# Will this change to a Trainium2 kernel pass its check?

The kernel runs 3 model parts in a row (persimmon, moonl, qwen317) on the 8 cores of one Trainium2 chip. It is written with Tile and Bass and kept as a source tree under src/, which a build step joins into one file. The check builds it, runs it in the instruction-level simulator with the race detector on, and compares the outputs with a reference. The source before the change passes.

## The change

~~~diff
--- a/src/common/attend.py
+++ b/src/common/attend.py
@@ -53,10 +53,10 @@
             yield self.output(self.late_banks)
     def scores(self, u):
         job, pe = self.job, self.job.pe
-        u.banks = self.score_banks.next()
-        u.pair = u.banks[0].pair
+        banks = self.score_banks.next()
+        u.pair, u.banks = banks[0].pair, banks if u.keys > 512 else banks[:1]
         job.touch(u.pair, job.mem.table16, *self.view.operands[0])
-        hold(pe, u.banks[0].free, u.banks[1].free, *self.view.score_marks(u.tile))
+        hold(pe, *(b.free for b in u.banks), *self.view.score_marks(u.tile))
         for start in range(0, u.keys, 512):
             stop = min(start + 512, u.keys)
             terms = self.view.score_terms(u.head, u.tile, slice(start, stop))
@@ -74,7 +74,8 @@
         maxed = job.V.tick(job.dve.tensor_reduce(top, s, AX.X, Op.max, negate=True))
         hold(job.act, maxed, u.probs.free)
         u.exped = job.A.tick(job.act.activation(u.p, s, Act.Exp, bias=top, accum_out=u.total))
-        u.banks[0].free = u.banks[1].free = u.exped
+        for bank in u.banks:
+            bank.free = u.exped
     def flip(self, u):
         job, dve, pe = self.job, self.job.dve, self.job.pe
         hold(dve, u.exped)
--- a/src/persimmon/norm_in.py
+++ b/src/persimmon/norm_in.py
@@ -22,7 +22,7 @@
     return job.V.tick(dve.tensor_scalar(out[:], x[:], mean, scale, Op.subtract, Op.mult))
 def flip_half(job, half, normed, banks):
     m = job.mem
-    src, out = getattr(m, f"normed{half}"), getattr(m, f"flipped{half}")
+    src, out = getattr(m, f"normed{half}"), getattr(m, f"firstT{half}")
     job.touch(src, m.norm_cols)
     hold(job.dve, job.norm_cols_ready)
     hold(job.act, job.norm_cols_ready)
--- a/src/persimmon/opening.py
+++ b/src/persimmon/opening.py
@@ -38,31 +38,34 @@
         marks = norm_in.arrange(self.job, half)
         if half:
             plan.load_weights(self.job, marks[-2:])
-            plan.load_bias_rows(self.job)
         self.flipped.update(dict.fromkeys(range(3 * half, 3 * half + 3), marks))
     def banks(self, t):
-        return (self.mem.banks[7], self.mem.banks[6]) if t == 5 else (self.mem.banks[t % 3], self.mem.banks[3 + t % 3])
+        return (self.mem.banks[t], self.mem.banks[3 + t]) if t < 3 else (self.mem.banks[1], self.mem.banks[3])
     def all(self, t):
         self.full[t] = project(self.job, t, self.flipped[t], *self.banks(t))
+    def quarter(self, t, i):
+        self.full[t] = project(self.job, t, self.flipped[t], *self.banks(t), range(4 * i, 4 * i + 4))
     def begin(self, t):
         self.sets[t] = self.rotation.begin(t, self.full[t], *self.banks(t))
     def finish(self, t):
         self.rotation.finish(self.sets[t])
     def flip(self, t, bank):
         self.rotation.flip(t, self.sets[t], self.mem.banks[bank])
-    def projections(self, tiles, vectors):
-        for t in tiles:
-            self.all(t)
-            if t == 0:
-                self.spread(vectors)
-            if t == 1:
-                self.arrange(1)
-            self.begin(t)
-            if t:
-                self.finish(t - 1)
-            if t > 1:
-                self.flip(t - 2, 6 + t % 2)
-    def close(self, bank):
-        tables.columns(self.job, self.mem.banks[bank])
-        self.job.result([self.mem.hT], [self.sets[5].flipped])
+    def projections(self, vectors):
+        self.arrange(0)
+        self.all(0)
+        self.spread(vectors)
+        self.begin(0)
+        self.all(1)
+        self.arrange(1)
+        self.begin(1)
+        self.finish(0)
+        self.all(2)
+        self.begin(2)
+        self.finish(1)
+        self.flip(0, 7)
+        tables.columns(self.job, self.mem.banks[6])
+    def close(self):
+        plan.load_bias_rows(self.job)
+        self.job.result([self.mem.hT], [self.full[5]])
 
--- a/src/persimmon/plan.py
+++ b/src/persimmon/plan.py
@@ -30,15 +30,15 @@
         put(f"squares{i}", (128, 8, 64), F32, 164864 + 2048 * i, (0, 0))
         put(f"crossed{i}", (128, 8, 32), F32, 168960 + 1024 * i, (0, 0))
         put(f"qkr{i}", (128, 512), BF16, 171008 + 1024 * i, (0, 0))
-        put(f"qk_sums{i}", (128, 16), F32, 192256 + 64 * i, (0, 0))
-    put("turn_a", (128, 6, 2, 64), F32, 186112, (0, 0))
-    put("turn_b", (128, 6, 2, 32), F32, 189184, (0, 0))
+        put(f"qk_sums{i}", (128, 16), F32, 180288 + 64 * i, (0, 1))
+    put("turn_a", (128, 6, 2, 64), F32, 206432, (0.5, 0.5))
+    put("turn_b", (128, 6, 2, 32), F32, 193536, (0.5, 0.5))
     put("angles", (128, 2, 6, 16), BF16, 177792, (0, 0))
     put("head_gain", (128, 2, 64), F32, 183744, (0, 0))
     put("small_rows", (1, 896), BF16, 184256, (0, 0))
     put("norm_cols16", (128, 2, 16), BF16, 179968, (0, 0))
     put("norm_cols", (128, 2, 16), F32, 180032, (0, 0))
-    put("qkv_bias", (128, 768), BF16, 190720, (0, 0))
+    put("qkv_bias", (128, 768), BF16, 195072, (0.5, 0.5))
     put("normed0", (48, 2048), BF16, 147456, (0, 0))
     put("normed1", (48, 2048), BF16, 173056, (0, 0))
     put("table32", (128, 560), F32, 181248, (0, 0))
@@ -50,15 +50,17 @@
     attend.place(mem, "p_", 173056, (1, 2))
     for i in range(3):
         put(f"send{i}", (128, 2048), BF16, 181248 + 4096 * i, (1, 10))
-    put("flipped0", (128, 16, 48), BF16, 193536, (0, 4))
-    put("flipped1", (128, 16, 48), BF16, 195072, (0, 4))
+    put("firstT0", (128, 16, 48), BF16, 193536, (0, 0))
+    put("firstT1", (128, 16, 48), BF16, 195072, (0, 0))
+    put("flipped0", (128, 16, 48), BF16, 193536, (1, 4))
+    put("flipped1", (128, 16, 48), BF16, 195072, (1, 4))
     put("rows0", (48, 2048), BF16, 196608, (0, 11))
     put("rows1", (48, 2048), BF16, 200704, (0, 11))
     for t, at in enumerate((39936, 45056, 124160, 173056, 98304, 102400)):
         put(f"page{t}", (128, 2048), BF16, at, (9, 9))
     put("table16", (128, 560), BF16, 204800, (0, 11))
     put("vec_cols", (128, 128), F32, 205920, (0, 11))
-    put("bias_rows", (33, 2048), BF16, 206432, (0, 7))
+    put("bias_rows", (33, 2048), BF16, 206432, (1, 7))
     put("ones", (33, 128), BF16, 211776, (0, 7))
     put("room", (128, 32), F32, 210528, (0, 11))
     put("room2", (128, 32), F32, 210656, (0, 11))
--- a/src/persimmon/program.py
+++ b/src/persimmon/program.py
@@ -2,38 +2,49 @@
 from src.persimmon import attention, middle, mlp
 from src.persimmon.opening import Opening
 def opening(job, vectors, projected):
-    m, x = job.mem, job.exchange
+    m, x, waiting = job.mem, job.exchange, []
+    def step():
+        done = next(steps)
+        if done:
+            job.result([done[1]], done[2])
+            waiting.append(done[:2])
     with x.block([m.first0[:], m.first1[:]], sends=2):
         with job.section():
             first = Opening(job)
             first.norm(0)
-        x.gather(m.first0[:], m.flipped0[:])
+        x.gather(m.first0[:], m.firstT0[:])
         with job.section():
             first.norm(1)
-        x.gather(m.first1[:], m.flipped1[:])
+        x.gather(m.first1[:], m.firstT1[:])
     with job.section():
-        first.arrange(0)
-        first.projections(range(5), vectors)
+        first.projections(vectors)
         steps = attention.begin(job).tiles(range(6), job.send_rows)
         advance(steps, 2)
-        first.all(5)
+        for t in (3, 4, 5):
+            for i in range(4):
+                first.quarter(t, i)
+                step()
+                if i == 0:
+                    first.flip(t - 2, 7)
+                if i == 1:
+                    first.finish(t - 1)
+            first.begin(t)
         projected(first.full[5])
-        first.begin(5)
-        advance(steps, 1)
-        first.finish(4)
-        first.flip(3, 7)
-        advance(steps, 2)
+        step()
         first.flip(4, 7)
-        advance(steps, 1)
+        step()
         first.finish(5)
-        advance(steps, 2)
+        step()
+        step()
         first.flip(5, 7)
-        first.close(7)
-    return first.own, steps
-def attention_and_up(job, own, steps, raised):
+        first.close()
+    return first.own, steps, waiting
+def attention_and_up(job, own, steps, waiting, raised):
     m, x = job.mem, job.exchange
     received = m.numbered("recv", range(6))
-    for t in range(6):
+    for t, rows in waiting:
+        x.scatter(received[t][:], rows[:])
+    for t in range(len(waiting), 6):
         if t == 4:
             with job.section():
                 advance(steps, 1)
--- a/src/persimmon/qkv.py
+++ b/src/persimmon/qkv.py
@@ -1,10 +1,11 @@
 from src.common.order import hold
 from src.persimmon.config import BLOCKS, COLS
-def project(job, t, flipped, qk_bank, v_bank):
+def project(job, t, flipped, qk_bank, v_bank, blocks=range(BLOCKS)):
     m, pe = job.mem, job.pe
     job.touch(m.hT, m.wqkv, qk_bank.pair, v_bank.pair)
-    hold(pe, qk_bank.free, v_bank.free)
-    for k in range(BLOCKS):
+    if blocks.start == 0:
+        hold(pe, qk_bank.free, v_bank.free)
+    for k in blocks:
         hold(pe, flipped[k])
         if k % 8 == 0:
             hold(pe, *job.wqkv_marks[k // 8])
--- a/src/schedule.py
+++ b/src/schedule.py
@@ -17,9 +17,9 @@
         moonl_plan.load_gate_up(job, [mark])
         moonl_plan.load_attention(job, [mark])
     with job.tc.manual_schedule():
-        own, steps = persimmon_program.opening(job, VECTORS, lambda mark: moonl_plan.load_projections(job, [mark]))
+        opened = persimmon_program.opening(job, VECTORS, lambda mark: moonl_plan.load_projections(job, [mark]))
         with job.exchange.block([t[:] for t in buffers], sends=35):
-            persimmon_program.attention_and_up(job, own, steps, raised)
+            persimmon_program.attention_and_up(job, *opened, raised)
             units, steps, projected = handover.down_and_entry(job, TILES)
             moonl_program.attention_and_middle(job, TILES, steps, ending.cover(job))
             ending.run(job, projected, units.read)
~~~

## Review

The diff moves turn_a, turn_b, qkv_bias and qk_sums in src/persimmon/plan.py, changes the phases of bias_rows at its old address and adds firstT0 and firstT1 over the bytes of flipped0 and flipped1. The question for this look: which other tiles lie on those bytes, in which phases, and how do load_bias_rows and the other loaders order their writes?

~~~text
$ cat -n src/persimmon/plan.py | sed -n '1,80p'
1	import concourse.bass as bass
2	from src.common import attend
3	from src.common.arena import BF16, F32
4	EIGHT = ("core_a", "core_b", "hbm")
5	SHARDS = {
6	    **{f"persimmon_w_{n}": (None, EIGHT) for n in ("q", "k", "v", "up")},
7	    **{f"persimmon_b_{n}": (EIGHT,) for n in ("q", "k", "v", "up")},
8	    **{f"persimmon_w_{n}": (EIGHT, None) for n in ("o", "down")},
9	}
10	VECTORS = [f"persimmon_{n}" for n in ("g_m", "b_m", "b_up")]
11	def place(mem):
12	    put = mem.place
13	    put("first0", (128, 8, 16, 48), BF16, 0, (0, 0))
14	    put("first1", (128, 8, 16, 48), BF16, 12288, (0, 0))
15	    put("gathered0", (128, 8, 16, 48), BF16, 24576, (1, 4))
16	    put("gathered1", (128, 8, 16, 48), BF16, 36864, (1, 4))
17	    put("hT", (128, 16, 768), BF16, 24576, (0, 0))
18	    for i in range(6):
19	        put(f"recv{i}", (128, 2048), BF16, 4096 * i, (1, 11))
20	    put("wqkv", (128, 3, 16, 256), BF16, 49152, (0, 0))
21	    put("wup", (128, 16, 1024), BF16, 73728, (0, 4))
22	    put("wdn", (128, 8, 2048), BF16, 106496, (0, 6))
23	    put("wo", (128, 2, 2048), BF16, 139264, (0, 2))
24	    put("qkT", (128, 4, 768), BF16, 147456, (1, 2))
25	    put("v", (128, 6, 256), BF16, 153600, (0, 2))
26	    put("hidT", (128, 8, 6, 128), BF16, 139264, (3, 6))
27	    for i in range(2):
28	        put(f"qk{i}", (128, 8, 64), F32, 156672 + 2048 * i, (0, 0))
29	        put(f"turned{i}", (128, 8, 64), F32, 160768 + 2048 * i, (0, 0))
30	        put(f"squares{i}", (128, 8, 64), F32, 164864 + 2048 * i, (0, 0))
31	        put(f"crossed{i}", (128, 8, 32), F32, 168960 + 1024 * i, (0, 0))
32	        put(f"qkr{i}", (128, 512), BF16, 171008 + 1024 * i, (0, 0))
33	        put(f"qk_sums{i}", (128, 16), F32, 192256 + 64 * i, (0, 0))
34	    put("turn_a", (128, 6, 2, 64), F32, 186112, (0, 0))
35	    put("turn_b", (128, 6, 2, 32), F32, 189184, (0, 0))
36	    put("angles", (128, 2, 6, 16), BF16, 177792, (0, 0))
37	    put("head_gain", (128, 2, 64), F32, 183744, (0, 0))
38	    put("small_rows", (1, 896), BF16, 184256, (0, 0))
39	    put("norm_cols16", (128, 2, 16), BF16, 179968, (0, 0))
40	    put("norm_cols", (128, 2, 16), F32, 180032, (0, 0))
41	    put("qkv_bias", (128, 768), BF16, 190720, (0, 0))
42	    put("normed0", (48, 2048), BF16, 147456, (0, 0))
43	    put("normed1", (48, 2048), BF16, 173056, (0, 0))
44	    put("table32", (128, 560), F32, 181248, (0, 0))
45	    put("vec_rows", (128, 128), BF16, 183488, (0, 0))
46	    put("res0", (48, 2048), F32, 156672, (1, 5))
47	    put("res1", (48, 2048), F32, 164864, (1, 7))
48	    for i in range(2):
49	        put(f"relu{i}", (128, 384), F32, 151552 + 1536 * i, (3, 4))
50	    attend.place(mem, "p_", 173056, (1, 2))
51	    for i in range(3):
52	        put(f"send{i}", (128, 2048), BF16, 181248 + 4096 * i, (1, 10))
53	    put("flipped0", (128, 16, 48), BF16, 193536, (0, 4))
54	    put("flipped1", (128, 16, 48), BF16, 195072, (0, 4))
55	    put("rows0", (48, 2048), BF16, 196608, (0, 11))
56	    put("rows1", (48, 2048), BF16, 200704, (0, 11))
57	    for t, at in enumerate((39936, 45056, 124160, 173056, 98304, 102400)):
58	        put(f"page{t}", (128, 2048), BF16, at, (9, 9))
59	    put("table16", (128, 560), BF16, 204800, (0, 11))
60	    put("vec_cols", (128, 128), F32, 205920, (0, 11))
61	    put("bias_rows", (33, 2048), BF16, 206432, (0, 7))
62	    put("ones", (33, 128), BF16, 211776, (0, 7))
63	    put("room", (128, 32), F32, 210528, (0, 11))
64	    put("room2", (128, 32), F32, 210656, (0, 11))
65	    put("eps", (128, 2), F32, 210784, (0, 11))
66	def load_inputs(job):
67	    m, ins, load = job.mem, job.ins, job.stream.load
68	    job.touch(m.wqkv, m.norm_cols16)
69	    cols = ((j, ins[f"persimmon_{n}"].rearrange("(p k) -> p k", k=16)) for j, n in enumerate(("g_a", "b_a")))
70	    job.norm_cols_marks = [load(m.norm_cols16[:, j, :], src) for j, src in cols]
71	    job.wqkv_marks = [[], []]
72	    for part in range(2):
73	        for j, n in enumerate("qkv"):
74	            w = ins[f"persimmon_w_{n}"].rearrange("(p k) c -> p k c", k=16)
75	            ks = slice(8 * part, 8 * part + 8)
76	            job.wqkv_marks[part].append(load(m.wqkv[:, j, ks, :], w[:, ks, :]))
77	def load_rows(job, batch, angles):
78	    m, ins, at = job.mem, job.ins, 0
79	    job.touch(m.small_rows, m.angles)
80	    for n in ("b_q", "b_k", "b_v", "g_qn", "g_kn"):
~~~

Lines 34 to 65 of src/persimmon/plan.py give the tiles with a pair of numbers each; in the diff, turn_a gets 206432, where bias_rows lies, turn_b 193536, where flipped0 lies, and qkv_bias 195072, where flipped1 lies. How load_bias_rows and the other loaders order their writes was not shown. The question, from line 77 on: who writes turn_a, turn_b, qkv_bias and bias_rows, on which engine or queue, and after which marks?

~~~text
$ cat -n src/persimmon/plan.py | sed -n '77,150p'
77	def load_rows(job, batch, angles):
78	    m, ins, at = job.mem, job.ins, 0
79	    job.touch(m.small_rows, m.angles)
80	    for n in ("b_q", "b_k", "b_v", "g_qn", "g_kn"):
81	        src = ins[f"persimmon_{n}"].rearrange("(o c) -> o c", o=1)
82	        batch.load(m.small_rows[:, at : at + src.shape[1]], src)
83	        at += src.shape[1]
84	    for j, n in enumerate(("cos", "sin")):
85	        angles.load(m.angles[:, j], ins[f"persimmon_{n}"].rearrange("(t p) c -> p t c", p=128))
86	def load_weights(job, after):
87	    m, ins, load = job.mem, job.ins, job.stream.load
88	    job.touch(m.wo, m.wup, m.wdn)
89	    wo = ins["persimmon_w_o"].rearrange("(k p) c -> p k c", p=128)
90	    job.wo_marks = [load(m.wo[:, k, :], wo[:, k, :], after) for k in range(2)]
91	    wup = ins["persimmon_w_up"].rearrange("(k p) c -> p k c", p=128)
92	    job.wup_marks = [load(m.wup[:, 4 * k : 4 * k + 4, :], wup[:, 4 * k : 4 * k + 4, :]) for k in range(4)]
93	    wdn = ins["persimmon_w_down"].rearrange("(k p) c -> p k c", p=128)
94	    job.wdn_marks = [load(m.wdn[:, 2 * k : 2 * k + 2, :], wdn[:, 2 * k : 2 * k + 2, :]) for k in range(4)]
95	def load_own_rows(job, half, j, batch):
96	    rows, first = getattr(job.mem, f"rows{half}"), job.rank if batch.engine is job.sp else job.rank_on_act
97	    row = first * 16 + 128 * (3 * half + j)
98	    batch.load(rows[16 * j : 16 * j + 16, :], job.ins["persimmon_x"][bass.ds(row, 16), :])
99	def load_bias_rows(job):
100	    job.touch(job.mem.bias_rows)
101	    job.bias_row_marks = []
102	    for row, n in ((0, "b_o"), (32, "b_down")):
103	        b = job.ins[f"persimmon_{n}"].rearrange("(o c) -> o c", o=1)
104	        job.bias_row_marks.append(job.stream.load(job.mem.bias_rows[row : row + 1, :], b))
~~~

Lines 99 to 104 of src/persimmon/plan.py show load_bias_rows touching bias_rows and loading through job.stream.load without marks; the writers of turn_a, turn_b and qkv_bias are not in these lines. Line 3 imports src/common/arena.py. The question: what do the place numbers, such as the diff's (0.5, 0.5), and touch mean, and do they order a new tile after the readers of the tile below it?

~~~text
$ cat -n src/common/arena.py | sed -n '1,80p'
1	from concourse import mybir
2	from src.common.order import Ring
3	F32, BF16 = mybir.dt.float32, mybir.dt.bfloat16
4	SIZE = {F32: 4, BF16: 2}
5	BASE = 16512
6	BYTES = 212736
7	class Bank:
8	    def __init__(self, pair, half):
9	        self.pair = pair
10	        self.f32 = pair[:, 512 * half : 512 * half + 512]
11	        self.b16 = self.f32.bitcast(BF16)
12	        self.free = None
13	class Arena:
14	    def __init__(self, nc):
15	        self.nc, self.placed, self.mem = nc, [], {}
16	        self.slab = nc.alloc_sbuf_tensor("slab", [128, BYTES], mybir.dt.uint8)
17	        self.pairs = [nc.alloc_psum_tensor(f"pair{i}", [128, 1024], F32) for i in range(4)]
18	        self.banks = [Bank(self.pairs[i // 2], i % 2) for i in range(8)]
19	    def place(self, name, shape, dtype, at, phases):
20	        size = SIZE[dtype]
21	        for n in shape[1:]:
22	            size *= n
23	        assert at % 32 == 0 and at + size <= BYTES, (name, at, size)
24	        for other, lo, hi, first, last in self.placed:
25	            apart = at >= hi or lo >= at + size or phases[0] > last or first > phases[1]
26	            assert apart, f"{name} at {at}+{size} meets {other} at {lo}..{hi}"
27	        self.placed.append((name, at, at + size, *phases))
28	        self.mem[name] = self.nc.alloc_sbuf_tensor_at(name, list(shape), dtype, offset=BASE + at)
29	        return self.mem[name]
30	    def __getattr__(self, name):
31	        return self.__dict__["mem"][name]
32	    def numbered(self, name, numbers):
33	        return [self.mem[f"{name}{i}"] for i in numbers]
34	    def ring(self, *numbers):
35	        return Ring(self.banks[i] for i in numbers)
~~~

Lines 22 to 26 of src/common/arena.py show that the pair of numbers is a range of phases used for an overlap assertion only. touch was not in those lines. Open: whether turn_b and qkv_bias, written over firstT0 and firstT1, wait for the sends. The question: where in src/ do turn_a, turn_b, qkv_bias, qk_sums, bias_rows, flipped0, flipped1, touch and result occur?

~~~text
$ grep -rnE 'turn_a|turn_b|qkv_bias|qk_sums|m\.bias_rows|bias_row_marks|def touch|def result|flipped\{|m\.flipped|load_bias_rows|small_rows|def gather|def scatter|def put_mark' src
src/common/exchange.py:19:    def scatter(self, dst, src):
src/common/exchange.py:21:    def gather(self, dst, src):
src/common/job.py:29:    def touch(self, *tensors):
src/common/job.py:34:    def result(self, tensors, marks):
src/persimmon/norm_in.py:25:    src, out = getattr(m, f"normed{half}"), getattr(m, f"flipped{half}")
src/persimmon/tail.py:8:    job.touch(res, m.ones, m.bias_rows)
src/persimmon/tail.py:9:    hold(job.pe, job.bias_row_marks[1], job.ones_ready)
src/persimmon/tail.py:10:    bias = m.ones[32:33, :], m.bias_rows[32:33, :]
src/persimmon/opening.py:41:            plan.load_bias_rows(self.job)
src/persimmon/plan.py:33:        put(f"qk_sums{i}", (128, 16), F32, 192256 + 64 * i, (0, 0))
src/persimmon/plan.py:34:    put("turn_a", (128, 6, 2, 64), F32, 186112, (0, 0))
src/persimmon/plan.py:35:    put("turn_b", (128, 6, 2, 32), F32, 189184, (0, 0))
src/persimmon/plan.py:38:    put("small_rows", (1, 896), BF16, 184256, (0, 0))
src/persimmon/plan.py:41:    put("qkv_bias", (128, 768), BF16, 190720, (0, 0))
src/persimmon/plan.py:79:    job.touch(m.small_rows, m.angles)
src/persimmon/plan.py:82:        batch.load(m.small_rows[:, at : at + src.shape[1]], src)
src/persimmon/plan.py:99:def load_bias_rows(job):
src/persimmon/plan.py:100:    job.touch(job.mem.bias_rows)
src/persimmon/plan.py:101:    job.bias_row_marks = []
src/persimmon/plan.py:104:        job.bias_row_marks.append(job.stream.load(job.mem.bias_rows[row : row + 1, :], b))
src/persimmon/middle.py:14:    job.touch(res, rows, m.room2, m.ones, m.bias_rows)
src/persimmon/middle.py:15:    hold(job.pe, job.bias_row_marks[0], job.ones_ready)
src/persimmon/middle.py:17:    bias = m.ones[0:1, :], m.bias_rows[0:1, :]
src/persimmon/middle.py:27:    rows, out = getattr(m, f"rows{half}"), getattr(m, f"flipped{half}")
src/persimmon/program.py:10:        x.gather(m.first0[:], m.flipped0[:])
src/persimmon/program.py:13:        x.gather(m.first1[:], m.flipped1[:])
src/persimmon/program.py:42:            x.gather(m.gathered0[:], m.flipped0[:])
src/persimmon/program.py:54:    x.gather(m.gathered1[:], m.flipped1[:])
src/persimmon/rotate.py:10:    job.touch(m.ones, m.small_rows, m.qkv_bias, m.head_gain, *(b.pair for b in banks))
src/persimmon/rotate.py:13:    pe.matmul(banks[0].f32, m.ones[:1, :], m.small_rows[:, :512], start=True, stop=True)
src/persimmon/rotate.py:14:    full = job.P.tick(pe.matmul(banks[1].f32[:, :384], m.ones[:1, :], m.small_rows[:, 512:], start=True, stop=True))
src/persimmon/rotate.py:16:    banks[0].free = job.V.tick(job.dve.tensor_copy(m.qkv_bias[:, :512], banks[0].f32))
src/persimmon/rotate.py:18:    job.act.activation(m.qkv_bias[:, 512:], banks[1].f32[:, :256], Act.Copy)
src/persimmon/rotate.py:25:    job.touch(m.turn_a, m.turn_b, m.angles, m.head_gain)
src/persimmon/rotate.py:32:            pool.tensor_tensor(m.turn_a[:, :, j, to], cos, every(to), Op.mult)
src/persimmon/rotate.py:33:            last = G.tick(pool.tensor_tensor(m.turn_b[:, :, j, to], sin, every(other), Op.mult))
src/persimmon/rotate.py:35:            last = G.tick(pool.tensor_scalar(m.turn_b[:, :, j, to], m.turn_b[:, :, j, to], sign * scale, None, Op.mult))
src/persimmon/rotate.py:36:        last = G.tick(pool.tensor_copy(m.turn_a[:, :, j, rest], every(rest)))
src/persimmon/rotate.py:39:            last = G.tick(pool.tensor_scalar(m.turn_a[:, :, j, :], m.turn_a[:, :, j, :], scale, None, Op.mult))
src/persimmon/rotate.py:44:        self.crossed, self.qkr, self.sums = (getattr(m, f"{n}{i}") for n in ("crossed", "qkr", "qk_sums"))
(45 lines in all)
~~~

The grep named src/persimmon/rotate.py: line 16 has a job.dve copy into qkv_bias, line 18 a job.act one, and lines 32 to 39 have pool writes of turn_a and turn_b; src/persimmon/middle.py:15 and src/persimmon/tail.py:9 hold on bias_row_marks. Five of 45 lines were cut off. The question: what do those writes and the reads of qkv_bias, turn_a and turn_b hold on, and what ring reuse is there per tile?

~~~text
$ cat -n src/persimmon/rotate.py | sed -n '1,80p'
1	from concourse import mybir
2	from src.common.norms import inverse_root
3	from src.common.order import Ring, hold
4	from src.persimmon.config import EPS, HEAD, SCALE, TILES, TURN
5	Op, Act = mybir.AluOpType, mybir.ActivationFunctionType
6	AX = mybir.AxisListType
7	PARTS = ((slice(0, TURN), slice(TURN, 2 * TURN), -1.0), (slice(TURN, 2 * TURN), slice(0, TURN), 1.0))
8	def spread_rows(job, landed, angles_landed, banks):
9	    m, pe = job.mem, job.pe
10	    job.touch(m.ones, m.small_rows, m.qkv_bias, m.head_gain, *(b.pair for b in banks))
11	    job.ones_ready = job.V.tick(job.dve.memset(m.ones[:], 1.0))
12	    hold(pe, job.ones_ready, landed)
13	    pe.matmul(banks[0].f32, m.ones[:1, :], m.small_rows[:, :512], start=True, stop=True)
14	    full = job.P.tick(pe.matmul(banks[1].f32[:, :384], m.ones[:1, :], m.small_rows[:, 512:], start=True, stop=True))
15	    hold(job.dve, full)
16	    banks[0].free = job.V.tick(job.dve.tensor_copy(m.qkv_bias[:, :512], banks[0].f32))
17	    hold(job.act, full)
18	    job.act.activation(m.qkv_bias[:, 512:], banks[1].f32[:, :256], Act.Copy)
19	    gains = m.head_gain[:].rearrange("p j e -> p (j e)")
20	    banks[1].free = job.A.tick(job.act.activation(gains, banks[1].f32[:, 256:384], Act.Copy))
21	    job.spread_marks = [banks[0].free, banks[1].free]
22	    job.angles_landed = angles_landed
23	def tables(job):
24	    m, pool, G = job.mem, job.pool, job.G
25	    job.touch(m.turn_a, m.turn_b, m.angles, m.head_gain)
26	    hold(pool, *job.spread_marks, job.angles_landed)
27	    cos, sin = m.angles[:, 0], m.angles[:, 1]
28	    for j, scale in ((0, SCALE), (1, 1.0)):
29	        every = lambda cut: m.head_gain[:, j, cut].unsqueeze(1).broadcast_to([128, TILES, cut.stop - cut.start])
30	        rest = slice(2 * TURN, HEAD)
31	        for to, other, sign in PARTS:
32	            pool.tensor_tensor(m.turn_a[:, :, j, to], cos, every(to), Op.mult)
33	            last = G.tick(pool.tensor_tensor(m.turn_b[:, :, j, to], sin, every(other), Op.mult))
34	            hold(pool, last)
35	            last = G.tick(pool.tensor_scalar(m.turn_b[:, :, j, to], m.turn_b[:, :, j, to], sign * scale, None, Op.mult))
36	        last = G.tick(pool.tensor_copy(m.turn_a[:, :, j, rest], every(rest)))
37	        if scale != 1.0:
38	            hold(pool, last)
39	            last = G.tick(pool.tensor_scalar(m.turn_a[:, :, j, :], m.turn_a[:, :, j, :], scale, None, Op.mult))
40	    job.turn_ready = last
41	class Scratch:
42	    def __init__(self, m, i):
43	        self.qk, self.turned, self.squares = (getattr(m, f"{n}{i}") for n in ("qk", "turned", "squares"))
44	        self.crossed, self.qkr, self.sums = (getattr(m, f"{n}{i}") for n in ("crossed", "qkr", "qk_sums"))
45	        self.squared = self.reduced = self.summed = self.flipped = self.ready = None
46	class Rotation:
47	    def __init__(self, job):
48	        self.job, self.sets = job, Ring([Scratch(job.mem, i) for i in range(2)])
49	    def begin(self, t, full, qk_bank, v_bank):
50	        job, m, s = self.job, self.job.mem, self.sets.next()
51	        dve, act, pool = job.dve, job.act, job.pool
52	        job.touch(m.qkv_bias, m.v, m.turn_a, m.turn_b, qk_bank.pair, v_bank.pair)
53	        job.touch(s.qk, s.turned, s.squares, s.crossed)
54	        hold(dve, full, s.squared, s.summed, *job.spread_marks)
55	        flat = s.qk[:].rearrange("p h e -> p (h e)")
56	        qk = qk_bank.free = job.V.tick(dve.tensor_tensor(flat, qk_bank.f32, m.qkv_bias[:, :512], Op.add))
57	        hold(act, qk, s.reduced)
58	        s.squared = job.A.tick(act.activation(s.squares[:], s.qk[:], Act.Square))
59	        v_bank.free = job.V.tick(dve.tensor_tensor(m.v[:, t, :], v_bank.f32[:, :256], m.qkv_bias[:, 512:], Op.add))
60	        job.v_marks[t] = v_bank.free
61	        four = lambda ap: ap.rearrange("p (j h) e -> p j h e", j=2)
62	        spread = lambda ap: ap.unsqueeze(2).broadcast_to([128, 2, 4, ap.shape[-1]])
63	        hold(pool, qk, job.turn_ready, s.ready)
64	        turned = job.G.tick(pool.tensor_tensor(four(s.turned[:]), four(s.qk[:]), spread(m.turn_a[:, t]), Op.mult))
65	        for to, other, _ in PARTS:
66	            crossed = four(s.crossed[:, :, to])
67	            last = job.G.tick(pool.tensor_tensor(crossed, four(s.qk[:, :, other]), spread(m.turn_b[:, t, :, to]), Op.mult))
68	        hold(pool, turned, last)
69	        both = s.turned[:, :, : 2 * TURN]
70	        s.summed = job.G.tick(pool.tensor_tensor(both, both, s.crossed[:], Op.add))
71	        return s
72	    def finish(self, s):
73	        job, dve = self.job, self.job.dve
74	        sums, scale = s.sums[:, :8], s.sums[:, 8:]
75	        job.touch(s.sums, s.qkr, s.squares, s.turned)
76	        hold(dve, s.squared)
77	        s.reduced = job.V.tick(dve.tensor_reduce(sums, s.squares[:], AX.X, Op.add))
78	        ready = inverse_root(job, scale, sums, 1.0 / HEAD, EPS, s.reduced)
79	        hold(dve, ready, s.summed, s.flipped)
80	        out = s.qkr[:].rearrange("p (h e) -> p h e", h=8)
~~~

In src/persimmon/rotate.py pool reads turn_a at line 64 and turn_b at line 67 after a hold on the qk mark, while lines 16 and 18 write qkv_bias after holds on full, the PE mark of line 14, with no send mark in these lines. Hazards: the bias_rows load over turn_a, writes over firstT0 and firstT1 during the sends. src/common/job.py:29 defines touch. The question: does touch or result order overlapping tiles?

~~~text
$ cat -n src/common/job.py | sed -n '1,60p'
1	from contextlib import contextmanager
2	from src.common.arena import Arena
3	from src.common.exchange import Exchange
4	from src.common.order import Clock, hold
5	from src.common.stream import Stream
6	class Job:
7	    def __init__(self, tc, ins, outs):
8	        self.tc, self.nc, self.ins, self.outs = tc, tc.nc, ins, outs
9	        nc = tc.nc
10	        self.pe, self.dve, self.act, self.pool, self.sp = nc.tensor, nc.vector, nc.scalar, nc.gpsimd, nc.sync
11	        self.P, self.V, self.A, self.G = (Clock(tc, f"{n}_count") for n in ("pe", "dve", "act", "pool"))
12	        self.mem = Arena(nc)
13	        self.early, self.late = tc.alloc_semaphore("section_open"), tc.alloc_semaphore("section_result")
14	        self.stream = Stream(self, depth=12)
15	        self.exchange = Exchange(self)
16	        self.rank, self.rank_on_act = self.sp.partition_id(), self.act.partition_id()
17	        self.done, self.results = None, []
18	    @contextmanager
19	    def section(self):
20	        self.done, self.results = {(self.early, 1): [], (self.late, 1): []}, []
21	        with self.tc.tile_critical(done=self.done):
22	            self.pe.nop().then_inc(self.early, 1)
23	            yield
24	            hold(self.pool, *self.results)
25	            self.pool.nop().then_inc(self.late, 1)
26	        self.done = None
27	    def send_rows(self, tile):
28	        return getattr(self.mem, f"send{tile % 3}")
29	    def touch(self, *tensors):
30	        listed = self.done[self.early, 1]
31	        for t in tensors:
32	            if all(t.name != x.name for x in listed):
33	                listed.append(t[:])
34	    def result(self, tensors, marks):
35	        self.done[self.late, 1] += [t[:] for t in tensors]
36	        self.results += marks
~~~

Lines 21 to 33 of src/common/job.py show that touch only lists tiles under the early semaphore of a section, and line 14 builds job.stream at depth 12; apart from the pool hold on the results in line 24, at the section's end, nothing there waits between two engines inside one section, so bias_rows over turn_a hangs on what load does. The question: which engine issues job.stream.load, and after which marks and slot counts?

~~~text
$ cat -n src/common/stream.py | sed -n '1,60p'
1	from src.common.order import Mark, hold
2	class Stream:
3	    def __init__(self, job, depth):
4	        self.job, self.depth, self.count = job, depth, 0
5	        self.sems = [job.tc.alloc_semaphore(f"load{i}") for i in range(depth)]
6	    def load(self, dst, src, after=()):
7	        sp, lap, sem = self.job.sp, self.count // self.depth, self.sems[self.count % self.depth]
8	        if lap:
9	            sp.wait_ge(sem, 16 * lap)
10	        hold(sp, *after)
11	        sp.dma_start(dst, src).then_inc(sem, 16)
12	        self.count += 1
13	        return Mark(sem, 16 * lap + 16)
14	class Batch:
15	    def __init__(self, job, engine, name):
16	        self.engine, self.sem, self.count = engine, job.tc.alloc_semaphore(name), 0
17	    def load(self, dst, src):
18	        self.engine.dma_start(dst, src).then_inc(self.sem, 16)
19	        self.count += 1
20	    def landed(self):
21	        return Mark(self.sem, 16 * self.count)
~~~

Lines 6 to 13 of src/common/stream.py issue every load on sp, with a wait on the lap of its own load semaphore and on the given marks; line 104 of src/persimmon/plan.py gives none. The question: which other waits or instructions does src/ put on sp, and which loads pass marks, that could order the bias_rows load after the pool reads of turn_a in begin(5)?

~~~text
$ grep -rnE '\bsp\b|stream\.load|\bload\(|Batch\(|load_projections' src
src/qwen317/plan.py:45:        job.kcache_marks[i] = job.stream.load(m.kcache[:, 4 * i : 4 * i + 4, :], src[:, 4 * i : 4 * i + 4], after)
src/qwen317/plan.py:50:    job.vcache_marks = [job.stream.load(m.vcache[:, 4 * i : 4 * i + 4], src[:, 4 * i : 4 * i + 4], after) for i in range(4)]
src/qwen317/plan.py:52:    m, load = job.mem, job.stream.load
src/qwen317/plan.py:57:        job.wqkv3_marks.append(load(m.wqkv3[:, :, at : at + width], w, after))
src/qwen317/plan.py:59:    job.wo3_mark = load(m.wo3[:], wo, after)
src/qwen317/plan.py:61:    m, ins, load = job.mem, job.ins, job.stream.load
src/qwen317/plan.py:66:        job.small3_marks.append(load(m.gain3[:, j, :], g, after))
src/qwen317/plan.py:68:        job.small3_marks.append(load(m.angles3[:, j, :], ins[f"qwen317_{n}"].broadcast_to([32, 64]), after))
src/qwen317/plan.py:70:    job.small3_marks.append(load(m.pick[:], pick[:, :], after))
src/qwen317/finish.py:49:        job.sp.dma_start(job.outs[2][:, cut], job.mem.y2[rows, :])
src/moonl/plan.py:60:def load_projections(job, after):
src/moonl/plan.py:61:    m, ins, load = job.mem, job.ins, job.stream.load
src/moonl/plan.py:65:    job.wkv_mark = load(m.wkv[:], by_block("w_kv"), after)
src/moonl/plan.py:70:            job.wq2_marks.append(load(m.wq2[:, :, at : at + width], src, after))
src/moonl/plan.py:71:    job.wlift_mark = load(m.wlift[:], by_block("w_lift")[:, :, bass.ds(odd * 256, 512)], after)
src/moonl/plan.py:75:        job.angle2_marks.append(load(m.angles2[:, j], src.rearrange("(t p) c -> p t c", p=128)))
src/moonl/plan.py:79:            job.angle2_marks.append(load(m.own_angles[at : at + 16, half, j, :], own))
src/moonl/plan.py:81:    job.flag_mark = load(m.odd_flag[:], flags[bass.ds(odd, 1), :].rearrange("o p -> p o"))
src/moonl/plan.py:86:    job.wo2_mark = job.stream.load(m.wo2[:], wo, after)
src/moonl/plan.py:88:    m, load = job.mem, job.stream.load
src/moonl/plan.py:95:            job.wgu_marks.append(load(m.wgu[:, ks, 512 * j : 512 * j + 512], w[:, ks, :], after))
src/moonl/plan.py:100:    job.wdn2_marks[part] = job.stream.load(m.wdn2[:, ks, :], w[:, ks, :], after)
src/schedule.py:20:        own, steps = persimmon_program.opening(job, VECTORS, lambda mark: moonl_plan.load_projections(job, [mark]))
src/common/stream.py:6:    def load(self, dst, src, after=()):
src/common/stream.py:7:        sp, lap, sem = self.job.sp, self.count // self.depth, self.sems[self.count % self.depth]
src/common/stream.py:9:            sp.wait_ge(sem, 16 * lap)
src/common/stream.py:10:        hold(sp, *after)
src/common/stream.py:11:        sp.dma_start(dst, src).then_inc(sem, 16)
src/common/stream.py:17:    def load(self, dst, src):
src/common/tables.py:9:def load(job):
src/common/tables.py:16:    batch = Batch(job, job.act, "tables_landed")
src/common/tables.py:17:    batch.load(job.mem.table32[:], source[:, :])
src/common/tables.py:34:    batch = Batch(job, job.act, "vectors_landed")
src/common/tables.py:38:        batch.load(m.vec_rows[at : at + n, :], src.rearrange("(n p) -> n p", p=P))
src/common/exchange.py:42:            self.job.sp.dma_start(out[128 * t : 128 * t + 16, :], rows)
src/common/exchange.py:43:            self.job.sp.dma_start(out[128 * t + 16 : 128 * t + 128, :], page[16:, :])
src/common/job.py:10:        self.pe, self.dve, self.act, self.pool, self.sp = nc.tensor, nc.vector, nc.scalar, nc.gpsimd, nc.sync
src/common/job.py:16:        self.rank, self.rank_on_act = self.sp.partition_id(), self.act.partition_id()
src/persimmon/opening.py:12:        batches = [Batch(job, engine, f"own_rows{half}") for half, engine in enumerate((job.sp, job.act))]
src/persimmon/opening.py:18:        tables.load(job)
(58 lines in all)
~~~

The listed lines gave sp loads in src/moonl/plan.py from line 65 on, some with marks passed as after (lines 65, 70 and 71) and some without (lines 75, 79 and 81), the call of load_projections with a mark at src/schedule.py:20, and the own_rows0 batch of src/persimmon/opening.py:12; none of the 40 shown holds a pool mark, and 18 of 58 lines were cut off. The question: in src/persimmon/opening.py, what order stands before arrange and spread, and which marks would order firstT0 and firstT1 before turn_b and qkv_bias?

~~~text
$ cat -n src/persimmon/opening.py | sed -n '1,68p'
1	from src.common import norms, tables
2	from src.common.stream import Batch
3	from src.persimmon import norm_in, plan
4	from src.persimmon.qkv import project
5	from src.persimmon.rotate import Rotation, spread_rows
6	from src.persimmon.rotate import tables as turn_tables
7	class Opening:
8	    def __init__(self, job):
9	        m = self.mem = job.mem
10	        self.job = job
11	        job.touch(m.rows0, m.rows1)
12	        batches = [Batch(job, engine, f"own_rows{half}") for half, engine in enumerate((job.sp, job.act))]
13	        for j in range(3):
14	            for half, batch in enumerate(batches):
15	                plan.load_own_rows(job, half, j, batch)
16	        self.own = [[b.landed()] for b in batches]
17	        plan.load_inputs(job)
18	        tables.load(job)
19	        self.rows, self.angles = Batch(job, job.act, "rows_landed"), Batch(job, job.act, "angles_landed")
20	        plan.load_rows(job, self.rows, self.angles)
21	        job.act.preload_act_table_set("natural_log_exp_and_others")
22	        norms.constants(job)
23	        job.v_marks, job.qkT_marks = [None] * 6, [None] * 6
24	        self.rotation, self.sets, self.full, self.flipped = Rotation(job), {}, {}, {}
25	    def norm(self, half):
26	        job, m = self.job, self.mem
27	        normed = norm_in.norm_half(job, half, self.own[half])
28	        if not half:
29	            tables.cast(job)
30	            norm_in.columns(job)
31	        job.pe_ready = job.tables_ready
32	        norm_in.flip_half(job, half, normed, m.banks[4:6] if half else m.banks[6:8])
33	    def spread(self, vectors):
34	        tables.vectors(self.job, vectors)
35	        spread_rows(self.job, self.rows.landed(), self.angles.landed(), self.mem.banks[6:8])
36	        turn_tables(self.job)
37	    def arrange(self, half):
38	        marks = norm_in.arrange(self.job, half)
39	        if half:
40	            plan.load_weights(self.job, marks[-2:])
41	            plan.load_bias_rows(self.job)
42	        self.flipped.update(dict.fromkeys(range(3 * half, 3 * half + 3), marks))
43	    def banks(self, t):
44	        return (self.mem.banks[7], self.mem.banks[6]) if t == 5 else (self.mem.banks[t % 3], self.mem.banks[3 + t % 3])
45	    def all(self, t):
46	        self.full[t] = project(self.job, t, self.flipped[t], *self.banks(t))
47	    def begin(self, t):
48	        self.sets[t] = self.rotation.begin(t, self.full[t], *self.banks(t))
49	    def finish(self, t):
50	        self.rotation.finish(self.sets[t])
51	    def flip(self, t, bank):
52	        self.rotation.flip(t, self.sets[t], self.mem.banks[bank])
53	    def projections(self, tiles, vectors):
54	        for t in tiles:
55	            self.all(t)
56	            if t == 0:
57	                self.spread(vectors)
58	            if t == 1:
59	                self.arrange(1)
60	            self.begin(t)
61	            if t:
62	                self.finish(t - 1)
63	            if t > 1:
64	                self.flip(t - 2, 6 + t % 2)
65	    def close(self, bank):
66	        tables.columns(self.job, self.mem.banks[bank])
67	        self.job.result([self.mem.hT], [self.sets[5].flipped])
~~~

Lines 54 to 67 of src/persimmon/opening.py give the old order, with load_bias_rows in arrange(1) at line 41; no line there holds a send mark before spread, so firstT0 and firstT1 stay open, depending on exchange. The list of sp uses was cut off at 40 of 58. The question: does the complete list of places naming sp hold any wait for pool before the bias_rows load?

~~~text
$ grep -rnE '\bsp\b|\.sync\b' src
src/qwen317/finish.py:49:        job.sp.dma_start(job.outs[2][:, cut], job.mem.y2[rows, :])
src/common/stream.py:7:        sp, lap, sem = self.job.sp, self.count // self.depth, self.sems[self.count % self.depth]
src/common/stream.py:9:            sp.wait_ge(sem, 16 * lap)
src/common/stream.py:10:        hold(sp, *after)
src/common/stream.py:11:        sp.dma_start(dst, src).then_inc(sem, 16)
src/common/exchange.py:42:            self.job.sp.dma_start(out[128 * t : 128 * t + 16, :], rows)
src/common/exchange.py:43:            self.job.sp.dma_start(out[128 * t + 16 : 128 * t + 128, :], page[16:, :])
src/common/job.py:10:        self.pe, self.dve, self.act, self.pool, self.sp = nc.tensor, nc.vector, nc.scalar, nc.gpsimd, nc.sync
src/common/job.py:16:        self.rank, self.rank_on_act = self.sp.partition_id(), self.act.partition_id()
src/persimmon/opening.py:12:        batches = [Batch(job, engine, f"own_rows{half}") for half, engine in enumerate((job.sp, job.act))]
src/persimmon/plan.py:96:    rows, first = getattr(job.mem, f"rows{half}"), job.rank if batch.engine is job.sp else job.rank_on_act
~~~

The complete list naming sp shows loads, two store sites and the lines src/common/stream.py:9-10 as its waits, none naming pool; in src/persimmon no such wait occurs, so bias_rows over turn_a stays unordered on these lines. Open: firstT0 and firstT1 against the sends. The question, from src/common/exchange.py:21 of the earlier grep: what does gather do with its source, and when is it free for turn_b?

~~~text
$ cat -n src/common/exchange.py | sed -n '1,60p'
1	from contextlib import contextmanager
2	from concourse import mybir
3	from concourse.replica_groups import get_cc_xor_peer_info
4	CORES = 8
5	ALL = [list(range(CORES))]
6	class Exchange:
7	    def __init__(self, job):
8	        self.job, self.call, self.used = job, None, 0
9	    @contextmanager
10	    def block(self, buffers, sends):
11	        with self.job.tc.collective(replica_groups=ALL, sems=sends, shared_outs=buffers) as self.call:
12	            self.used = 0
13	            yield
14	    def send(self, dst, src, **pattern):
15	        sem = self.call.sems[self.used]
16	        self.used += 1
17	        count = self.call.remote_dma_broadcast_einops(dst, src, remote_sem=sem, **pattern)
18	        self.call.wait_inc(sem, count, acquire=[dst])
19	    def scatter(self, dst, src):
20	        self.send(dst, src, rearrange="R (S i) n -> S (R i) n")
21	    def gather(self, dst, src):
22	        self.send(dst, src, repeat="R p k i -> S p R k i")
23	    def stack_rows(self, dst, src):
24	        self.send(dst, src, repeat="R p n -> S (R p) n")
25	    def to_first(self, pages):
26	        sem = self.call.sems[self.used]
27	        self.used += 1
28	        for arm in self.job.tc.SwitchCoreId([mybir.EngineType.Pool], n=128):
29	            rank = arm.logical % CORES
30	            first = arm.logical - rank
31	            if rank:
32	                peer = get_cc_xor_peer_info(arm.logical, rank)
33	                to = dict(pid=peer.peer_pid, routing_id=peer.peer_routing_id, dma_engine_mask=peer.peer_dma_mask)
34	                for page, rows in pages:
35	                    self.call.remote_dma(page[16 * rank : 16 * rank + 16, :], rows, remote_sem=sem, **to)
36	            else:
37	                masks = [get_cc_xor_peer_info(first + r, r).peer_dma_mask for r in range(1, CORES)]
38	                count = len(pages) * sum(m.bit_count() for m in masks)
39	                self.call.wait_inc(sem, count, acquire=[page[:] for page, _ in pages])
40	    def store(self, out, pages, tiles):
41	        for t, (page, rows) in zip(tiles, pages):
42	            self.job.sp.dma_start(out[128 * t : 128 * t + 16, :], rows)
43	            self.job.sp.dma_start(out[128 * t + 16 : 128 * t + 128, :], page[16:, :])
~~~

Lines 14 to 22 of src/common/exchange.py show gather as a remote send whose wait_inc acquires the destination; they do not say when the source firstT0 is free, so that hazard stays open. The question, from the diff of src/common/attend.py: does attend.place put a p_ tile on qk_sums at 180288, and how do the score banks wait and which steps yield rows?

~~~text
$ cat -n src/common/attend.py | sed -n '1,80p'
1	from concourse import mybir
2	from src.common.arena import BF16, F32
3	from src.common.order import Ring, Slot, hold
4	from src.common.warm import keep
5	Op, Act = mybir.AluOpType, mybir.ActivationFunctionType
6	AX = mybir.AxisListType
7	def place(mem, prefix, at, phases):
8	    for i in range(2):
9	        mem.place(f"{prefix}probs{i}", (128, 768), BF16, at + 1536 * i, phases)
10	        mem.place(f"{prefix}probsT{i}", (128, 768), BF16, at + 3072 + 1536 * i, phases)
11	        mem.place(f"{prefix}mixT{i}", (128, 256), BF16, at + 6144 + 512 * i, phases)
12	    mem.place(f"{prefix}soft_room", (128, 8), F32, at + 7168, phases)
13	def advance(steps, n):
14	    for _ in range(n):
15	        assert next(steps) is None
16	def finish(steps):
17	    while (done := next(steps)) is None:
18	        pass
19	    return done
20	class Unit:
21	    def __init__(self, tile, head):
22	        self.tile, self.head, self.keys = tile, head, 128 * (tile + 1)
23	class Attention:
24	    def __init__(self, job, view):
25	        m = job.mem
26	        self.job, self.view = job, view
27	        self.score_banks = Ring([m.banks[0:2], m.banks[2:4]])
28	        self.flip_banks, self.mix_bank = m.ring(4, 5), m.banks[6]
29	        self.out_banks, self.late_banks = m.ring(7), m.ring(7, 0, 1, 2, 3)
30	        pair = lambda name: Ring([Slot(getattr(m, f"{view.prefix}{name}{i}")) for i in range(2)])
31	        self.probs, self.flips, self.mixes = pair("probs"), pair("probsT"), pair("mixT")
32	        self.room = getattr(m, f"{view.prefix}soft_room")
33	        self.rooms = Ring([self.room[:, 2 * i : 2 * i + 2] for i in range(4)])
34	        self.chunks, self.copies = [], []
35	    def tiles(self, tiles, send):
36	        units = [Unit(t, h) for t in tiles for h in range(self.view.heads)]
37	        n = len(units)
38	        for i in range(-2, n + 1):
39	            keep(self.job, self.out_banks.items[0], self.view.fillers.get(i, 0))
40	            if i + 2 < n:
41	                self.scores(units[i + 2])
42	            if 0 <= i + 1 < n:
43	                self.soften(units[i + 1])
44	            if 0 <= i < n:
45	                self.flip(units[i])
46	            if i >= 1:
47	                self.mix(units[i - 1])
48	            done = [self.output(self.out_banks) for _ in range(min(self.view.chunks_a_step, len(self.chunks)))]
49	            if i >= 1 and units[i - 1].head == self.view.heads - 1:
50	                self.collect(units[i - 1], send(units[i - 1].tile))
51	            yield done[-1] if done else None
52	        while self.chunks:
53	            yield self.output(self.late_banks)
54	    def scores(self, u):
55	        job, pe = self.job, self.job.pe
56	        u.banks = self.score_banks.next()
57	        u.pair = u.banks[0].pair
58	        job.touch(u.pair, job.mem.table16, *self.view.operands[0])
59	        hold(pe, u.banks[0].free, u.banks[1].free, *self.view.score_marks(u.tile))
60	        for start in range(0, u.keys, 512):
61	            stop = min(start + 512, u.keys)
62	            terms = self.view.score_terms(u.head, u.tile, slice(start, stop))
63	            for j, (q, k) in enumerate(terms):
64	                ends = stop < u.keys and j == len(terms) - 1
65	                pe.matmul(u.pair[:, start:stop], q, k, start=j == 0, stop=ends)
66	        u.scored = job.P.tick(pe.matmul(u.pair[:, u.keys - 128 : u.keys], job.ident, job.causal, start=False, stop=True))
67	    def soften(self, u):
68	        job = self.job
69	        u.probs, room = self.probs.next(), self.rooms.next()
70	        top, u.total = room[:, 0:1], room[:, 1:2]
71	        job.touch(u.pair, self.room, u.probs.t)
72	        u.p, s = u.probs.t[:, : u.keys], u.pair[:, : u.keys]
73	        hold(job.dve, u.scored)
74	        maxed = job.V.tick(job.dve.tensor_reduce(top, s, AX.X, Op.max, negate=True))
75	        hold(job.act, maxed, u.probs.free)
76	        u.exped = job.A.tick(job.act.activation(u.p, s, Act.Exp, bias=top, accum_out=u.total))
77	        u.banks[0].free = u.banks[1].free = u.exped
78	    def flip(self, u):
79	        job, dve, pe = self.job, self.job.dve, self.job.pe
80	        hold(dve, u.exped)
~~~

Lines 8 to 12 of src/common/attend.py end the p_ tiles at 173056 + 7168 + 32 = 180256, so qk_sums at 180288 does not meet them; scores holds each bank's free mark, and yields give the last output of a step. The release of the firstT0 source stays open. The question for the check: does the unmarked bias_rows load race with the pool reads of turn_a?

## Verdict

1. The diff puts turn_a at 206432, under bias_rows. turn_a ends at 206432 + 6*2*64*4 = 209504, bias_rows at 206432 + 2048*2 = 210528. The phases (0.5, 0.5) and (1, 7) satisfy only the assertion in arena.py:24-26; they create no wait.
2. Before, turn_a lay at 186112, apart from bias_rows, so the early load in arrange(1) needed no wait. Now close() issues it after flip(5), in the same section.
3. rotate.py:63-64: in begin(5) pool reads turn_a after the DVE mark qk, itself after full[5]. plan.py:99-104 loads bias_rows rows 0 and 32 with no after mark. stream.py:6-13 issues it on sp, which waits on its lap semaphore and passed marks. The sp grep over src shows no wait for pool. The projections callback gives sp full[5], a PE mark earlier than the pool read.
4. touch (job.py:29-33) lists tiles per section and orders nothing between sp and pool inside it; the result hold is on pool, at the section's end.
5. qk_sums: p_ tiles end at 180256 (attend.py:8-12), below 180288; closed.
6. Open: whether sends have finished reading firstT0 and firstT1 before turn_b and qkv_bias overwrite them; exchange.py:14-22 acquires only destinations. Scatters of waiting rows and the quarter order were not worked through to the end; likely sound.
7. The heaviest risk is step 3: the DMA write and the pool read of turn_a are unordered, so a data race.

Forecast: data race.

## The check

~~~text
tile_stack_persimmon_moonl_qwen317.py: 43 modules, 1893 lines
E   concourse.bass_interp.WorkerRaceCondition: Worker process crashed during simulation: 1 (exit code 1), 2 (exit code 1), 3 (exit code 1), 4 (exit code 1), 5 (exit code 1), 6 (exit code 1), 7 (exit code 1), 8 (exit code 1)
E   Worker 1 raised bass_rust.RaceCondition: Single-core race (core 0)
E   WRITE(timed_kernel/bias_rows_168) without proper synchronization with prior op READ(timed_kernel/turn_a_128) which is Pool instruction #41, but this WRITE is only synchronized with Pool instructions through #40. The current op is SDMA packets on HWDGE queue of SP (qSPDynamicHW) engines 0 (#40 on engine 0).
E   Prior Instruction I-1411 :  PL TensorTensor wait:S[dve_count]>=83 out=[dt.float32@timed_kernel/turned1_123_set:[[512, 128], [1, 512]]] in=[dt.float32@timed_kernel/qk1_122_set:[[512, 128], [1, 512]], dt.float32@timed_kernel/turn_a_128_set+640:[[768, 128], [64, 2], [0, 4], [1, 64]]] op=AluOpType.mult  update:S[pool_count]++1 layer=timed_kernel
E   Current Instruction I-1665 :  SP DMACopy wait:S[load1]>=48 out=[dt.bfloat16@timed_kernel/bias_rows_168_set:[[2048, 1], [1, 2048]]] in=[dt.bfloat16@persimmon_b_o_set:[[2048, 1], [1, 2048]]] queue=qSPDynamicHW mode=Copy oob_is_err=True cce_op=AluOpType.bypass single_packet=False ant_dge_precooked=True  update:S[load1]+=16 layer=timed_kernel
E   Prior READ AP: PhysicalAccessPattern(ap=[[768, 128], [64, 2], [0, 4], [1, 64]], offset=640, dtype=dt.float32, dynamic_ap_info=None, memref='timed_kernel/turn_a_128', memsetref='timed_kernel/turn_a_128_set', shape_register=None, bass_ap=None)
E   Current WRITE AP: PhysicalAccessPattern(ap=[[2048, 1], [1, 2048]], offset=0, dtype=dt.bfloat16, dynamic_ap_info=None, memref='timed_kernel/bias_rows_168', memsetref='timed_kernel/bias_rows_168_set', shape_register=None, bass_ap=None)
E   Shadow view of prior READ:635
E   Shadow view of current WRITE:716
E   Prior Instruction Traceback:
E     File "test_sim_stack_persimmon_moonl_qwen317.py", line 1161, in test_tile_stack_persimmon_moonl_qwen317
E       _rtest()
E     File "test_sim_stack_persimmon_moonl_qwen317.py", line 867, in test_tile_stack_persimmon_moonl_qwen317
E       _ret = tile_stack_persimmon_moonl_qwen317_kernel(tc, ins, outs)
E     File "src/main.py:9, in tile_stack_persimmon_moonl_qwen317_kernel
E       schedule__run(common_job__Job(tc, ins, outs))
E     File "src/schedule.py:20, in schedule__run
E       opened = persimmon_program__opening(job, schedule__VECTORS, lambda mark: moonl_plan__load_projections(job, [mark]))
E     File "src/persimmon/program.py:31, in persimmon_program__opening
E       first.begin(t)
E     File "src/persimmon/opening.py:49, in begin
E       self.sets[t] = self.rotation.begin(t, self.full[t], *self.banks(t))
E     File "src/persimmon/rotate.py:64, in begin
E       turned = job.G.tick(pool.tensor_tensor(four(s.turned[:]), four(s.qk[:]), spread(m.turn_a[:, t]), persimmon_rotate__Op.mult))
E   Current Instruction Traceback:
E     File "test_sim_stack_persimmon_moonl_qwen317.py", line 1161, in test_tile_stack_persimmon_moonl_qwen317
E       _rtest()
E     File "test_sim_stack_persimmon_moonl_qwen317.py", line 867, in test_tile_stack_persimmon_moonl_qwen317
E       _ret = tile_stack_persimmon_moonl_qwen317_kernel(tc, ins, outs)
E     File "src/main.py:9, in tile_stack_persimmon_moonl_qwen317_kernel
E       schedule__run(common_job__Job(tc, ins, outs))
E     File "src/schedule.py:20, in schedule__run
E       opened = persimmon_program__opening(job, schedule__VECTORS, lambda mark: moonl_plan__load_projections(job, [mark]))
E     File "src/persimmon/program.py:40, in persimmon_program__opening
E       first.close()
E     File "src/persimmon/opening.py:69, in close
E       persimmon_plan__load_bias_rows(self.job)
E     File "src/persimmon/plan.py:106, in persimmon_plan__load_bias_rows
E       job.bias_row_marks.append(job.stream.load(job.mem.bias_rows[row : row + 1, :], b))
E     File "src/common/stream.py:11, in load
E       sp.dma_start(dst, src).then_inc(sem, 16)
E   caused by RuntimeError: in instruction I-1665: OpDebugInfo(OpDebugInfoData { op_name: None, tensorizer_id: None, filename: Some("tile_stack_persimmon_moonl_qwen317.py"), lineno: Some(119), bass_funcname: Some("common_stream__Stream.load"), kernel_name: Some("test_tile_stack_persimmon_moonl_qwen317:timed_kernel"), 
E   (The other workers' errors are in this exception's `raised`, and on stderr.)
1 failed
~~~

## Finding the cause

The check names a race: the SP write of bias_rows (plan.py:106) was ordered only through Pool instruction 40, against the turn_a read of rotate.py:64, number 41. Line 70 of src/persimmon/rotate.py ticks summed after holding turned, so it could serve as the mark. The question: where in src/ is summed set or replaced, and who calls load_bias_rows?

~~~text
$ grep -rnE 'summed|load_bias_rows|def close|\.close\(|bias_row_marks' src
src/persimmon/tail.py:9:    hold(job.pe, job.bias_row_marks[1], job.ones_ready)
src/persimmon/opening.py:68:    def close(self):
src/persimmon/opening.py:69:        plan.load_bias_rows(self.job)
src/persimmon/plan.py:101:def load_bias_rows(job):
src/persimmon/plan.py:103:    job.bias_row_marks = []
src/persimmon/plan.py:106:        job.bias_row_marks.append(job.stream.load(job.mem.bias_rows[row : row + 1, :], b))
src/persimmon/middle.py:15:    hold(job.pe, job.bias_row_marks[0], job.ones_ready)
src/persimmon/program.py:40:        first.close()
src/persimmon/rotate.py:45:        self.squared = self.reduced = self.summed = self.flipped = self.ready = None
src/persimmon/rotate.py:54:        hold(dve, full, s.squared, s.summed, *job.spread_marks)
src/persimmon/rotate.py:70:        s.summed = job.G.tick(pool.tensor_tensor(both, both, s.crossed[:], Op.add))
src/persimmon/rotate.py:79:        hold(dve, ready, s.summed, s.flipped)
~~~

The grep shows summed set at src/persimmon/rotate.py:70 in begin, besides the None of line 45, and load_bias_rows called at src/persimmon/opening.py:69. So sets[5].summed is the pool mark of begin(5), which follows the turn_a read on line 64. The question for this run: does holding both bias_rows loads on that mark end the race, and is anything else left that fails?

The message names SP's DMA write of bias_rows without synchronization with Pool's read of turn_a, Pool instruction 41, while the write is ordered through 40. The change put turn_a at 206432, the address of bias_rows, and moved load_bias_rows into close() (opening.py:69). The tracebacks name begin, rotate.py:64, from program.py:31, and load_bias_rows, plan.py:106, from program.py:40. plan.py:106 passes no after mark, so sp waits only on load1 >= 48, an earlier load's completion. The arena phases are an assertion, and touch orders nothing inside the section. The pool mark summed, ticked at rotate.py:70 after a hold on turned, follows the last turn_a read of begin(5); the load needs it.

~~~diff
--- a/src/persimmon/opening.py
+++ b/src/persimmon/opening.py
@@ -66,6 +66,6 @@
         self.flip(0, 7)
         tables.columns(self.job, self.mem.banks[6])
     def close(self):
-        plan.load_bias_rows(self.job)
+        plan.load_bias_rows(self.job, [self.sets[5].summed])
         self.job.result([self.mem.hT], [self.full[5]])
 
--- a/src/persimmon/plan.py
+++ b/src/persimmon/plan.py
@@ -98,10 +98,10 @@
     rows, first = getattr(job.mem, f"rows{half}"), job.rank if batch.engine is job.sp else job.rank_on_act
     row = first * 16 + 128 * (3 * half + j)
     batch.load(rows[16 * j : 16 * j + 16, :], job.ins["persimmon_x"][bass.ds(row, 16), :])
-def load_bias_rows(job):
+def load_bias_rows(job, after):
     job.touch(job.mem.bias_rows)
     job.bias_row_marks = []
     for row, n in ((0, "b_o"), (32, "b_down")):
         b = job.ins[f"persimmon_{n}"].rearrange("(o c) -> o c", o=1)
-        job.bias_row_marks.append(job.stream.load(job.mem.bias_rows[row : row + 1, :], b))
+        job.bias_row_marks.append(job.stream.load(job.mem.bias_rows[row : row + 1, :], b, after))
 
~~~

The bias_rows loads wait for the pool mark of begin(5), so the race with turn_a goes. The kernel likely passes; the least certain point is the reuse of firstT0 and firstT1 by turn_b and qkv_bias, whose release after the sends was not seen.

~~~text
tile_stack_persimmon_moonl_qwen317.py: 43 modules, 1893 lines
Relative error of output 0 in the simulator: 3.856e-03
Relative error of output 1 in the simulator: 5.331e-03
Relative error of output 2 in the simulator: 5.075e-03
1 passed
~~~

The fix was run again with one part left out at a time (lines of the changed kernel):
- src/persimmon/opening.py:69: needed; without it: E   TypeError: persimmon_plan__load_bias_rows() missing 1 required positional argument: 'after'
- src/persimmon/plan.py:101: needed; without it: E   TypeError: persimmon_plan__load_bias_rows() takes 1 positional argument but 2 were given
- src/persimmon/plan.py:106: needed; without it: E   concourse.bass_interp.WorkerRaceCondition: Worker process crashed during simulation: 1 (exit code 1), 2 (exit code 1), 3 (exit code 1), 4 (exit code 1), 5 (exit code 1), 6 (exit code 1), 7 (exit c

## Why

The change places turn_a at 206432, where bias_rows lies, and moves load_bias_rows into close() in src/persimmon/opening.py. The load carried no after mark: SP's DMA write of bias_rows, waiting on load1 >= 48, was ordered only through Pool instruction 40, while Pool's turn_a read in begin(5) (src/persimmon/rotate.py:64) was 41, and worker 1 raised RaceCondition. With both bias_rows loads held on sets[5].summed, ticked after that read, the kernel passed; with src/persimmon/plan.py:106 left out, WorkerRaceCondition came back, its printed message cut before any tile is named. In these runs, loading bias_rows without a Pool mark passed while turn_a lay on other bytes, failed once they shared bytes and the load came after the read, and passed again with a Pool mark ticked after the last turn_a read.

Read before the verdict: src/persimmon/plan.py:1-80, src/persimmon/plan.py:77-150, src/common/arena.py:1-80, src/persimmon/rotate.py:1-80, src/common/job.py:1-60, src/common/stream.py:1-60, src/persimmon/opening.py:1-68, src/common/exchange.py:1-60, src/common/attend.py:1-80.
